# Will this change to a Trainium2 kernel pass its check?

The kernel runs 3 model parts in a row (loftr, citri, dsdec) on the 8 cores of one Trainium2 chip. It is written with Tile and Bass and kept as a source tree under src/, which a build step joins into one file. The check builds it, runs it in the instruction-level simulator with the race detector on, and compares the outputs with a reference. The source before the change passes.

## The change

~~~diff
--- a/src/common/exchange.py
+++ b/src/common/exchange.py
@@ -7,6 +7,13 @@
             cc.wait_inc(recv, inc, acquire=[dst])
         return cc.last_trigger
 GATHER = dict(repeat="R p f -> S p R f")
+def probe(k, i, sem, value):
+    pool = k.nc.gpsimd
+    for arm in pool.switch_core_id(n=CHIP_ARMS):
+        pool.wait_ge(sem, value)
+        pool.remote_sem_update(remote_sem=getattr(k.pair, f"dbg{i}"), local_sem=getattr(k.sent, f"dbg{i}"), **target(arm, arm.logical % 8 ^ 1))
+    pool.wait_ge(getattr(k.sent, f"dbg{i}"), 16)
+    pool.wait_ge(getattr(k.pair, f"dbg{i}"), 16)
 def to_partner(k, ready, dst, src, there, credit=None, more=None):
     pool = k.nc.gpsimd
     for arm in pool.switch_core_id(n=CHIP_ARMS):
--- a/src/common/kernel.py
+++ b/src/common/kernel.py
@@ -19,7 +19,7 @@
         self.ring = [tc.alloc_semaphore(f"ring{i}") for i in range(RING)]
         self.go = tc.alloc_semaphore("go")
         self.small, self.fin, self.mark = sems("small", SMALL), sems("fin", SECTIONS), sems("mark", MARKS)
-        self.far, self.sent, self.own = sems("far", ROWS, fresh=True), sems("sent", ROWS + " pair"), sems("own", "y0 y1")
-        self.pair = sems("pair", "credit h3 parts", fresh=True)
+        self.far, self.sent, self.own = sems("far", ROWS, fresh=True), sems("sent", ROWS + " pair dbg0 dbg1 dbg2 dbg3 dbg4"), sems("own", "y0 y1")
+        self.pair = sems("pair", "credit h3 parts dbg0 dbg1 dbg2 dbg3 dbg4", fresh=True)
         self.y1 = tc.nc.dram_tensor("y1_every", [1024, 1024], BF)
 
--- a/src/schedule.py
+++ b/src/schedule.py
@@ -3,7 +3,7 @@
 from src.citri import norm as norm2
 from src.citri import out as out2
 from src.citri import plan as plan2
-from src.common import consts, rows, stream
+from src.common import consts, exchange, rows, stream
 from src.common.kernel import START
 from src.common.sections import close, section, solo
 from src.dsdec import cache, context, final, latent, scores, vectors, weights
@@ -68,17 +68,22 @@
         wo, up, rest = load.weights(k, "w_o", "w_mup", "w_mdown")
         stream.run(k, plan1.WO, [wo, load3.cache(k, 0), *stream.pieces(up), load3.cache(k, 1), *stream.pieces(rest)])
         n = load2.taps(k, n)
-        n = conv.diagonals(k, n, range(8))
-        n = down.begin(k, n)
+        pool = n
         n = state.total(k, n)
+        exchange.probe(k, 0, k.pe, n.pe)
         n = query.mix(k, n)
         n = o = oproj.run(k, n)
+        exchange.probe(k, 1, k.pe, n.pe)
+        n2 = conv.diagonals(k, pool, range(8))
+        n2 = down.begin(k, n2)
+        n = n._replace(pool=n2.pool)
         late = []
         def more(n):
             late.extend((n.pe, ((0, 7, n.act - 1, 0),)))
             return cache.turned(k, n, 1, late[1])
         n = mlp.norm(k, n, *between(k, 0, (3, 4, 0, 0)), more)
         n = mlp.up(k, n)
+        exchange.probe(k, 2, k.pe, n.pe)
         n = cache.copied(k, n, 1, late[1], late[0], alone=True)
         vectors.vectors(k)
         n = vectors.turn(k, n)
@@ -87,11 +92,13 @@
         stream.run(k, plan2.WDOWN, load2.second(k, o.pe))
         stream.run(k, plan3.WUK, [load3.keys(k), *load3.queries(k)])
         down.bias(k)
+        exchange.probe(k, 3, k.pe, n.pe)
         n, ready = conv.edges(k, n)
         n = load2.columns(k, vectors.columns(k, n, 2), 3)
         n = conv.run(k, n, ready)
         c = n.pe
         n = norm2.bias(k, vectors.blank(k, n))
+        exchange.probe(k, 4, k.pe, c)
         k.nc.gpsimd.nop().then_inc(k.mark.begun, 1)
         pe, one, two = [], ((4, 6, n.act + 5, 0),), []
         def fill(i, n):
~~~

## Review

The change adds five probe handshakes on gpsimd and moves conv.diagonals and down.begin after oproj.run with the saved pool count. This read of src/schedule.py asks which counts n carries around the moved lines and which calls stand on gpsimd near the probes.

~~~text
$ cat -n src/schedule.py | sed -n '1,80p'
1	from src.citri import conv, down, gate, pair, up
2	from src.citri import load as load2
3	from src.citri import norm as norm2
4	from src.citri import out as out2
5	from src.citri import plan as plan2
6	from src.common import consts, rows, stream
7	from src.common.kernel import START
8	from src.common.sections import close, section, solo
9	from src.dsdec import cache, context, final, latent, scores, vectors, weights
10	from src.dsdec import down as down3
11	from src.dsdec import load as load3
12	from src.dsdec import mlp as mlp3
13	from src.dsdec import oproj as oproj3
14	from src.dsdec import plan as plan3
15	from src.dsdec import query as query3
16	from src.loftr import kv, load, mlp, norm, oproj, out, query, state
17	from src.loftr import plan as plan1
18	def first(k):
19	    with section(k, "state", "01234567", plan1.STATE, ("state", 4, "ssend")):
20	        load.start(k)
21	        n = consts.fixed(k, START)
22	        n = kv.counts(k, state.blank(k, n))
23	        k.nc.tensor.wait_ge(k.dve, 1)
24	        consts.warm(k, 3, 38)
25	        n = g = norm.gains(k, n)
26	        consts.warm(k, 3, 8)
27	        n = s = norm.stats(k, n, 0)
28	        n = r = norm.rows(k, n, 0, s.act)
29	        consts.warm(k, 3, 24)
30	        n, ready = norm.blocks(k, n, 0, r.pe, g.act)
31	        n = s = norm.stats(k, n, 1)
32	        n = p = kv.first(k, n, 0, ready)
33	        n = u = norm.rows(k, n, 1, s.act)
34	        n = m = kv.low(k, n, 0, p.pe)
35	        n, ready = norm.blocks(k, n, 1, u.pe, g.act)
36	        n = e = kv.power(k, n, 0, m.dve)
37	        k.nc.tensor.wait_ge(k.pool, 3)
38	        n = p = kv.second(k, n, 0, ready)
39	        n = m = kv.low(k, n, 1, p.pe)
40	        n = kv.keys(k, n, 0, e.act)
41	        n = p = kv.first(k, n, 1)
42	        n = e = kv.power(k, n, 1, m.dve)
43	        n = kv.values(k, n, 0, p.pe)
44	        n = p = kv.second(k, n, 1)
45	        f = n
46	        n = kv.keys(k, n, 1, e.act)
47	        n = kv.values(k, n, 1, p.pe)
48	        consts.warm(k, 5, 4)
49	        kv.state(k, f, 0, k.mark.state)
50	        n = kv.state(k, n, 1, k.mark.state)
51	        n = query.project(k, n)
52	        n = load.columns(k, n)
53	        n = oproj.begin(k, n)
54	        n = consts.means(k, n)
55	        close(k, n, "state")
56	    return n
57	def between(k, b, bank):
58	    before = []
59	    def wait(n):
60	        before.append(n.pe)
61	        return cache.turned(k, n, b, (bank,))
62	    return wait, lambda n: cache.copied(k, n, b, (bank,), before[0], alone=True)
63	def second(k, n):
64	    a = k.a
65	    with section(k, "dense", "4567", plan1.DENSE + plan2.DENSE, ("begun", 1, "h3 y0r"), ("norm3", 1, "wup", "0123")):
66	        k.nc.sync.wait_ge(k.dve, n.dve)
67	        n = mlp.bias(k, n)
68	        wo, up, rest = load.weights(k, "w_o", "w_mup", "w_mdown")
69	        stream.run(k, plan1.WO, [wo, load3.cache(k, 0), *stream.pieces(up), load3.cache(k, 1), *stream.pieces(rest)])
70	        n = load2.taps(k, n)
71	        n = conv.diagonals(k, n, range(8))
72	        n = down.begin(k, n)
73	        n = state.total(k, n)
74	        n = query.mix(k, n)
75	        n = o = oproj.run(k, n)
76	        late = []
77	        def more(n):
78	            late.extend((n.pe, ((0, 7, n.act - 1, 0),)))
79	            return cache.turned(k, n, 1, late[1])
80	        n = mlp.norm(k, n, *between(k, 0, (3, 4, 0, 0)), more)
~~~

The read showed that n carries at least the fields pe, act and dve, that the section dense holds conv.diagonals at line 71 and down.begin at line 72, and that mlp.norm follows at line 80. This read of lines 81 to 150 asks what follows probes 2, 3 and 4 and where gpsimd is named.

~~~text
$ cat -n src/schedule.py | sed -n '81,150p'
81	        n = mlp.up(k, n)
82	        n = cache.copied(k, n, 1, late[1], late[0], alone=True)
83	        vectors.vectors(k)
84	        n = vectors.turn(k, n)
85	        n = mlp.down(k, n)
86	        stream.run(k, plan2.WUP, [*load2.up(k), *(load3.cache(k, b) for b in range(2, 4))])
87	        stream.run(k, plan2.WDOWN, load2.second(k, o.pe))
88	        stream.run(k, plan3.WUK, [load3.keys(k), *load3.queries(k)])
89	        down.bias(k)
90	        n, ready = conv.edges(k, n)
91	        n = load2.columns(k, vectors.columns(k, n, 2), 3)
92	        n = conv.run(k, n, ready)
93	        c = n.pe
94	        n = norm2.bias(k, vectors.blank(k, n))
95	        k.nc.gpsimd.nop().then_inc(k.mark.begun, 1)
96	        pe, one, two = [], ((4, 6, n.act + 5, 0),), []
97	        def fill(i, n):
98	            pe.append(n.pe)
99	            if i == 0:
100	                return out.copy(k, out.turn(k, n), n.pe + 2, (0,))
101	            if i == 1:
102	                return cache.turned(k, n, 2, one)
103	            if i == 2:
104	                n = cache.copied(k, n, 2, one, pe[1], alone=True)
105	                two.append((7, 4, 0, n.dve))
106	                return n
107	            k.nc.scalar.wait_ge(k.act, n.act)
108	            k.nc.scalar.nop().then_inc(k.mark.norm3, 1)
109	            k.nc.scalar.preload_act_table_set("gelu_apprx_tanh_and_others")
110	            return out.copy(k, cache.turned(k, n, 3, two), pe[0] + 2, (1, 2))
111	        n = norm2.run(k, n, c, fill)
112	        k.nc.vector.wait_ge(k.dve, n.dve)
113	        k.nc.vector.nop().then_inc(k.mark.h3, 1)
114	        k.nc.scalar.wait_ge(k.act, n.act)
115	        k.nc.scalar.nop().then_inc(k.mark.y0r, 1)
116	        close(k, n, "dense")
117	    k.tc.no_sync_barrier()
118	    return n, pe[3], two
119	def half(k, n, pe, two):
120	    with section(k, "pair", "01237", plan2.PAIR, ("gate", 3, "e2s psend", "45")):
121	        n = vectors.pad(k, n, k.a.wgate)
122	        dve = n.dve
123	        n = cache.copied(k, n, 3, two, pe)
124	        n = up.run(k, n, True, dve)
125	        n = vectors.gains(k, n, k.a.wq3, 0, 384, *(stream.landed(k, plan3.WQ + i) for i in range(stream.PIECES)))
126	        before = n.act
127	        stream.behind(k, 1)
128	        stream.run(k, plan2.WEX, [load2.excite(k)])
129	        load3.latent(k)
130	        n = up.run(k, n, False, free=[before - 3 + b for b in range(4)], between=down.rows(k, n, before))
131	        n = n._replace(pe=n.pe + 1)
132	        n = gate.sums(k, n, k.mark.gate)
133	        m, act = n, n.act
134	        n = down.partial(k, n, range(1), act)
135	        n = gate.squeeze(k, n, k.mark.gate)
136	        n = vectors.gains(k, n, k.a.wkv, 0, 72, (k.small.latent, 16))
137	        n = down.partial(k, n, range(1, 8), act)
138	        close(k, n, "pair")
139	    return n
140	def third(k, n):
141	    a = k.a
142	    with section(k, "gate", "01234567", plan3.GATE, ("kvs", 1, "kvs"), ("qs", 2, "qs y1r")):
143	        stream.behind(k, 2)
144	        stream.run(k, plan3.LAT[4], load3.third(k))
145	        t = cache.turn_keys(k, n, 5)
146	        n = gate.excite(k, t, lambda n: cache.copy_keys(k, n, 5, t.pe))
147	        n = down.own(k, n, range(5))
148	        n = gate.forward(k, n)
149	        n = q = query3.project(k, n)
150	        n = query3.absorb(k, n, q, k.mark.qs, k.mark.kvs)
~~~

The lines of schedule.py seen so far do not show how a remote update reaches a partner or how the semaphores are made. This read of src/common/exchange.py asks what target, the local_sem and the existing wait shapes look like.

~~~text
$ cat -n src/common/exchange.py | sed -n '1,70p'
1	from src.common.cores import CHIP_ARMS, engines, target
2	EVERY = [list(range(8))]
3	def broadcast(tc, *moves):
4	    with tc.collective(replica_groups=EVERY, shared_outs=[dst for dst, _, _ in moves], sems=len(moves)) as cc:
5	        incs = [cc.remote_dma_broadcast_einops(dst, src, remote_sem=recv, **pattern) for (dst, src, pattern), recv in zip(moves, cc.sems)]
6	        for (dst, _, _), recv, inc in zip(moves, cc.sems, incs):
7	            cc.wait_inc(recv, inc, acquire=[dst])
8	        return cc.last_trigger
9	GATHER = dict(repeat="R p f -> S p R f")
10	def to_partner(k, ready, dst, src, there, credit=None, more=None):
11	    pool = k.nc.gpsimd
12	    for arm in pool.switch_core_id(n=CHIP_ARMS):
13	        other = target(arm, arm.logical % 8 ^ 1)
14	        assert engines(arm, arm.logical % 8 ^ 1) == 16
15	        for sem, value in ready:
16	            pool.wait_ge(sem, value)
17	        pool.remote_dma(dst, src, remote_sem=there, local_sem=k.sent.pair, **other)
18	        if credit:
19	            pool.remote_sem_update(remote_sem=credit, local_sem=k.sent.pair, **other)
20	        if more:
21	            more(arm)
~~~

The semaphore lists that the change extends stand in src/common/kernel.py. This read asks what sems does with fresh=True, how many semaphores are allocated there and what n holds.

~~~text
$ cat -n src/common/kernel.py | sed -n '1,60p'
1	from collections import namedtuple
2	from types import SimpleNamespace
3	from src.common.arena import Arena
4	from src.common.ops import BF
5	Counts = namedtuple("Counts", "pe act dve pool")
6	START = Counts(0, 0, 0, 0)
7	RING = 8
8	SMALL = "gains taps citri dsdec edge x0 x1 loftr keys values latent bdown"
9	SECTIONS = "state dense pair gate attend project mlp final"
10	MARKS = "begun keep0 keep1 norm3 state gate kvs qs mixs os hid3 pair y0 y0r y1r h3 parts rows1 y1 out0 out1 out2 out3"
11	ROWS = "y0 y1 fs"
12	class Kernel:
13	    def __init__(self, tc, ins, outs):
14	        def sems(kind, names, **options):
15	            return SimpleNamespace(**{n: tc.alloc_semaphore(f"{kind}_{n}", **options) for n in names.split()})
16	        self.tc, self.nc, self.ins, self.outs = tc, tc.nc, ins, outs
17	        self.a = Arena(tc.nc)
18	        self.pe, self.act, self.dve, self.pool = (tc.alloc_semaphore(f"at_{n}") for n in Counts._fields)
19	        self.ring = [tc.alloc_semaphore(f"ring{i}") for i in range(RING)]
20	        self.go = tc.alloc_semaphore("go")
21	        self.small, self.fin, self.mark = sems("small", SMALL), sems("fin", SECTIONS), sems("mark", MARKS)
22	        self.far, self.sent, self.own = sems("far", ROWS, fresh=True), sems("sent", ROWS + " pair"), sems("own", "y0 y1")
23	        self.pair = sems("pair", "credit h3 parts", fresh=True)
24	        self.y1 = tc.nc.dram_tensor("y1_every", [1024, 1024], BF)
~~~

exchange.py lines 17 to 19 use k.sent.pair as local semaphore, kernel.py lines 22 and 23 show fresh=True for far and pair only, and schedule.py line 95 puts the begun increment on gpsimd ahead of norm2.run. Which lines of src/ name gpsimd, k.pool, mark.begun or the pool count?

~~~text
$ grep -rnE 'gpsimd|k\.pool|pool=|n\.pool|\.begun|"begun' src
src/citri/down.py:10:    k.nc.gpsimd.memset(a.pat[:, 0:6], 1.0).then_inc(k.pool, 1)
src/citri/down.py:11:    k.nc.gpsimd.memset(a.pat[:, 6:7], 128.0).then_inc(k.pool, 1)
src/citri/down.py:12:    k.nc.gpsimd.memset(a.pat[:, 7:14], 0.0).then_inc(k.pool, 1)
src/citri/down.py:13:    return n._replace(pool=n.pool + 3)
src/citri/gate.py:11:    nc.gpsimd.wait_ge(k.pool, n.pool)
src/citri/gate.py:12:    nc.gpsimd.tensor_copy(a.e2s[:, X].rearrange("p (b c) -> p b c", b=4), a.y0o[:, :, NEXT]).then_inc(mark, 1)
src/citri/conv.py:6:    k.nc.gpsimd.wait_ge(k.act, n.act)
src/citri/conv.py:9:        k.nc.gpsimd.affine_select(out=k.a.diag[:, b], in_=spread(taps, 2, 128), compare_op=OP.is_equal, fill=0.0, base=0,
src/citri/conv.py:10:                                  pattern=[[0, TAPS], [-1, 128]], channel_multiplier=1).then_inc(k.pool, 1)
src/citri/conv.py:11:    return n._replace(pool=n.pool + len(blocks))
src/citri/conv.py:15:    for engine, sem, h, (first, m, e) in ((nc.gpsimd, k.pool, 0, early), (nc.gpsimd, k.pool, 0, late), (nc.vector, k.dve, 1, early), (nc.gpsimd, k.pool, 1, late)):
src/citri/conv.py:21:        nc.gpsimd.tensor_copy(a.y0o[:, :, at:at + m], a.y0c[:, :, first:first + m]).then_inc(k.pool, 1)
src/citri/conv.py:23:    ready = (((k.pool, n.pool + 2),), ((k.pool, n.pool + 3), (k.dve, n.dve + 1)))
src/citri/conv.py:24:    return n._replace(dve=n.dve + 1, pool=n.pool + 5), ready
src/citri/pair.py:7:        k.nc.gpsimd.nop().then_inc(k.mark.pair, 1)
src/citri/pair.py:12:        k.nc.gpsimd.nop().then_inc(k.mark.parts, 1)
src/schedule.py:37:        k.nc.tensor.wait_ge(k.pool, 3)
src/schedule.py:65:    with section(k, "dense", "4567", plan1.DENSE + plan2.DENSE, ("begun", 1, "h3 y0r"), ("norm3", 1, "wup", "0123")):
src/schedule.py:95:        k.nc.gpsimd.nop().then_inc(k.mark.begun, 1)
src/schedule.py:222:        k.nc.gpsimd.nop().then_inc(k.mark.rows1, 1)
src/schedule.py:251:        k.nc.gpsimd.wait_ge(k.sent.pair, 48)
src/common/sections.py:8:    for engine, sem, count in ((k.nc.tensor, k.pe, n.pe), (k.nc.scalar, k.act, n.act), (k.nc.vector, k.dve, n.dve), (k.nc.gpsimd, k.pool, n.pool)):
src/common/stream.py:22:    k.nc.gpsimd.nop().then_inc(k.go, 1)
src/common/rows.py:4:    pool, rank = k.nc.gpsimd, arm.logical % 8
src/common/rows.py:12:    for arm in k.nc.gpsimd.switch_core_id(n=CHIP_ARMS):
src/common/rows.py:16:            k.nc.gpsimd.wait_ge(sem, engines(arm) * count)
src/common/consts.py:14:    nc.gpsimd.memset(a.ident[:], 0.0).then_inc(k.pool, 1)
src/common/consts.py:15:    nc.gpsimd.wait_ge(k.pool, n.pool + 1)
src/common/consts.py:16:    nc.gpsimd.affine_select(out=a.ident[:], in_=a.ident[:], compare_op=OP.not_equal, fill=1.0, base=0, pattern=[[-1, 128]], channel_multiplier=1).then_inc(k.pool, 1)
src/common/consts.py:17:    nc.gpsimd.memset(a.hT[:, :, NP:], 0.0).then_inc(k.pool, 1)
src/common/consts.py:18:    return n._replace(dve=n.dve + 8, pool=n.pool + 3)
src/common/exchange.py:11:    pool = k.nc.gpsimd
src/common/kernel.py:10:MARKS = "begun keep0 keep1 norm3 state gate kvs qs mixs os hid3 pair y0 y0r y1r h3 parts rows1 y1 out0 out1 out2 out3"
src/loftr/norm.py:8:    k.nc.tensor.wait_ge(k.pool, 2)
src/loftr/kv.py:24:    k.nc.gpsimd.wait_ge(k.small.edge, 16)
src/loftr/kv.py:26:        k.nc.gpsimd.tensor_copy(k.a.vv[:, t, 0:groups, 64:65], k.a.edge[:, t:t + 1].unsqueeze(1).broadcast_to([128, groups, 1])).then_inc(k.pool, 1)
src/loftr/kv.py:27:    return n._replace(pool=n.pool + 2)
src/loftr/kv.py:56:    for sem, value in ((k.dve, n.dve), (k.act, n.act), (k.pool, n.pool)):
src/loftr/state.py:5:    k.nc.gpsimd.memset(k.a.sn[:], 0.0).then_inc(k.pool, 1)
src/loftr/state.py:6:    k.nc.gpsimd.memset(k.a.sd[:], 0.0).then_inc(k.pool, 1)
(53 lines in all)
~~~

The grep shows conv.py lines 6 to 10 and down.py lines 10 to 12 as gpsimd work. Hazards: lost pool waits on diag and pat, the gpsimd queue blocking go (stream.py line 22) and begun, probe increments that may not reach 16 or race, the semaphore supply. How does lib/concourse define fresh semaphores, their limit and remote_sem_update?

~~~text
$ grep -rnE 'fresh|def remote_sem_update|def alloc_semaphore|[Oo]ut of semaphore|NUM_SEM|MAX_SEM|semaphores? (available|exhausted|left)|num_semaphores' lib/concourse
(library or docs, not printed)
~~~

The listing pointed to lib/concourse/tile_rust.pyi lines 734 to 749, for fresh semaphores; the limit was not shown. In src/common/stream.py line 22 gpsimd raises k.go: what waits for go there, and does run put work on the gpsimd queue?

~~~text
$ cat -n src/common/stream.py | sed -n '1,60p'
1	from src.common.kernel import RING
2	def run(k, first, loads):
3	    sp = k.nc.sync
4	    for i, (out, src, credits) in enumerate(loads, first):
5	        if i >= RING:
6	            sp.wait_ge(k.ring[i % RING], 16 * (i // RING))
7	        for sem, value in credits:
8	            sp.wait_ge(sem, value)
9	        sp.dma_start(out=out, in_=src).then_inc(k.ring[i % RING], 16)
10	PIECES = 4
11	def pieces(load):
12	    out, src, credits = load
13	    m = out.shape[1] // PIECES
14	    return [(out[:, i * m:i * m + m], src[:, i * m:i * m + m], () if i else credits) for i in range(PIECES)]
15	def landed(k, i):
16	    return k.ring[i % RING], 16 * (i // RING + 1)
17	def wait(engine, k, i, count=1):
18	    for j in range(count):
19	        engine.wait_ge(*landed(k, i + j))
20	def release(k):
21	    k.tc.no_sync_barrier()
22	    k.nc.gpsimd.nop().then_inc(k.go, 1)
23	    k.tc.no_sync_barrier()
24	def behind(k, i):
25	    k.nc.sync.wait_ge(k.go, i)
~~~

In stream.py the loads go to k.nc.sync (line 9), and gpsimd only raises go in release (line 22). The queue hazard remains for conv work. In src/citri/conv.py, which counts do diagonals, edges and run wait for, and does k.a.diag keep its pool guard?

~~~text
$ cat -n src/citri/conv.py | sed -n '1,60p'
1	from src.citri.config import CONV_N, FIRST, ORDER, OWN_IN, OWN_OUT, TAPS
2	from src.common.ops import OP, spread
3	from src.common.gemm import product
4	BANKS = (0, 1, 7)
5	def diagonals(k, n, blocks):
6	    k.nc.gpsimd.wait_ge(k.act, n.act)
7	    for b in blocks:
8	        taps = k.a.vc2[:, 0:88].rearrange("p (j b) -> p j b", b=8)[:, :, b]
9	        k.nc.gpsimd.affine_select(out=k.a.diag[:, b], in_=spread(taps, 2, 128), compare_op=OP.is_equal, fill=0.0, base=0,
10	                                  pattern=[[0, TAPS], [-1, 128]], channel_multiplier=1).then_inc(k.pool, 1)
11	    return n._replace(pool=n.pool + len(blocks))
12	def edges(k, n):
13	    nc, a = k.nc, k.a
14	    early, late = (128, 6, 2), (122, 6, 3)
15	    for engine, sem, h, (first, m, e) in ((nc.gpsimd, k.pool, 0, early), (nc.gpsimd, k.pool, 0, late), (nc.vector, k.dve, 1, early), (nc.gpsimd, k.pool, 1, late)):
16	        cols = a.y0c[:, 2 * h:2 * h + 2, first:first + m]
17	        engine.wait_ge(*((k.act, n.act) if h else (k.dve, n.dve)))
18	        engine.tensor_scalar(cols, cols, a.edge[:, e:e + 1], None, OP.mult).then_inc(sem, 1)
19	    at = 0
20	    for first, m in OWN_IN:
21	        nc.gpsimd.tensor_copy(a.y0o[:, :, at:at + m], a.y0c[:, :, first:first + m]).then_inc(k.pool, 1)
22	        at += m
23	    ready = (((k.pool, n.pool + 2),), ((k.pool, n.pool + 3), (k.dve, n.dve + 1)))
24	    return n._replace(dve=n.dve + 1, pool=n.pool + 5), ready
25	def run(k, n, ready):
26	    nc, a = k.nc, k.a
27	    for s, b in enumerate(ORDER):
28	        for sem, value in ready[s // 4] if s % 4 == 0 else ():
29	            nc.tensor.wait_ge(sem, value)
30	        out = a.f32(BANKS[s // 3])[:, (s % 3) * CONV_N:(s % 3 + 1) * CONV_N]
31	        ins = product(k, out, ((a.diag[:, b, j, :], a.y0c[:, b % 4, FIRST + j:FIRST + j + CONV_N]) for j in range(TAPS)))
32	        if s in (2, 5, 7):
33	            ins.then_inc(k.pe, 1)
34	            n = n._replace(pe=n.pe + 1)
35	    return n
36	def parts(a, i):
37	    out, at, m = [], 0, (3, 3, 2)[i]
38	    bank = a.f32(BANKS[i])[:, 0:m * CONV_N].rearrange("p (b c) -> p b c", b=m)
39	    for first, n in OWN_OUT:
40	        out.append((bank[:, :, first:first + n], slice(3 * i, 3 * i + m), slice(at, at + n), m))
41	        at += n
42	    return out
~~~

conv.py shows that run waits for k.pool at n.pool + 2 and that diagonals reads vc2 columns 0 to 88 after an act wait alone; diag is a.diag. The guard of the count stays, but vc2 and pat are now touched later. Which lines of src/ write or read vc2, pat and diag, and where are they placed?

~~~text
$ grep -rnE '\bvc2\b|\bpat\b|\bdiag\b' src
src/citri/down.py:10:    k.nc.gpsimd.memset(a.pat[:, 0:6], 1.0).then_inc(k.pool, 1)
src/citri/down.py:11:    k.nc.gpsimd.memset(a.pat[:, 6:7], 128.0).then_inc(k.pool, 1)
src/citri/down.py:12:    k.nc.gpsimd.memset(a.pat[:, 7:14], 0.0).then_inc(k.pool, 1)
src/citri/down.py:30:                nc.tensor.matmul(out[i], a.brow[:, i // 4, i % 4 * 128:i % 4 * 128 + 128], a.pat[:], start=i == 0, stop=False, skip_group_check=True)
src/citri/down.py:45:        bias = a.vc2[:, at:at + 1]
src/citri/norm.py:24:    return norms.scale(k, n, act, a.c2, a.rs3[:], a.h3, 128, a.vc2, [VEC["g_a"] + b for b in ORDER])
src/citri/norm.py:27:    bias = k.a.vc2[:, VEC["b_a"]:VEC["b_a"] + 8].rearrange("p (h q) -> p q h", h=2)
src/citri/gate.py:33:    nc.scalar.activation(out=a.sqb[:], in_=a.sq[:, 0:1], func=AF.Relu, scale=1 / 1024, bias=a.vc2[:, VEC["b_sq"]:VEC["b_sq"] + 1]).then_inc(k.act, 1)
src/citri/gate.py:45:    nc.vector.tensor_tensor(a.gl[:, 1, :], a.f32(4)[:, 0:8], a.vc2[:, VEC["b_ex"]:VEC["b_ex"] + 8], OP.add).then_inc(k.dve, 1)
src/citri/plan.py:3:    "ones10 vc2 diag wdown wsq vr3 vc3 csb cs turn ub mu2 c2 c2q rs3 pat qs qpad whose "
src/citri/plan.py:6:    "brow pat y0o gb2 h3 h3p hid2 vc2 wup wdown wsq ysb wgate latT3 vc3 wq3 wkv wex "
src/citri/conv.py:8:        taps = k.a.vc2[:, 0:88].rearrange("p (j b) -> p j b", b=8)[:, :, b]
src/citri/conv.py:9:        k.nc.gpsimd.affine_select(out=k.a.diag[:, b], in_=spread(taps, 2, 128), compare_op=OP.is_equal, fill=0.0, base=0,
src/citri/conv.py:31:        ins = product(k, out, ((a.diag[:, b, j, :], a.y0c[:, b % 4, FIRST + j:FIRST + j + CONV_N]) for j in range(TAPS)))
src/citri/up.py:21:            nc.vector.tensor_tensor(a.gb2[:, o:o + 1], out[:, 128:129], a.vc2[:, at:at + 1], OP.add).then_inc(k.dve, 1)
src/citri/load.py:15:    return consts.turn(k, n, k.a.vr2, 88, 7, k.a.vc2[:, 0:88])
src/citri/load.py:18:    n = consts.turn(k, n, k.a.vr2b, 49, bank, k.a.vc2[:, 88:137])
src/citri/load.py:20:    k.nc.scalar.mul(k.a.gl[:, 0, :], k.a.vc2[:, 129:137], 0.5).then_inc(k.act, 1)
src/common/arena.py:16:    ("vr1", [8, 128], BF), ("vr1b", [20, 128], BF), ("vc1", [128, 28], F32), ("vr2", [88, 128], BF), ("vr2b", [57, 128], BF), ("vc2", [128, 145], F32),
src/common/arena.py:31:    ("hid2", [128, 8, 2, 132], BF), ("pat", [128, 14], BF), ("precv", [128, 8, 128], BF), ("yT", [128, 8, 128], BF), ("ysb", [128, 8], BF),
src/common/arena.py:56:DIAG = [("diag", [128, 8, 11, 128], BF)]
src/common/arena.py:85:    g = put("diag", f, DIAG)
src/dsdec/plan.py:3:    "ident eps e2r sq sqb vc2 gl wex wuk x3f x3 x3q r3 r3c ones10 wq3 wkv qn qr turn wukT rot rotT lat4 lat5 latT4 latT5 wuv0 wdown hid2 precv yT y0o y1T "
~~~

vc2 columns 0 to 88 are written at load.py line 15, the other load.py write (line 18) starts at 88; diag is placed at arena.py line 85. Vc2 is closed for those lines. Who consumes begun, and what stands on gpsimd in the remainder of src/schedule.py with wait sent.pair 48 at line 251?

~~~text
$ cat -n src/schedule.py | sed -n '196,262p'
196	        consts.warm(k, 3, 24)
197	        close(k, n, "attend")
198	    return n
199	def run(k):
200	    a = k.a
201	    n = first(k)
202	    state.gather(k)
203	    n, *two = second(k, n)
204	    pair.norm(k, lambda arm: rows.arm_sends(k, arm, out.places(k), k.far.y0, k.sent.y0, ((k.mark.y0r, 1),)), *out.every(k), a.y0r[:])
205	    stream.release(k)
206	    with solo(k, "keep0", *out.every(k), a.y0r[:]):
207	        rows.keep(k, out.places(k), k.own.y0, (k.mark.y0r, 1))
208	        k.nc.sync.nop().then_inc(k.mark.keep0, 1)
209	    k.tc.no_sync_barrier()
210	    n = half(k, n, *two)
211	    gate.gather(k)
212	    stream.release(k)
213	    pair.parts(k, n)
214	    with solo(k, "y0", *out.every(k)):
215	        rows.landed(k, out.every(k), k.far.y0, 3, (k.own.y0, 48), k.mark.y0)
216	    rows.store(k, out.stores(k))
217	    n = third(k, n)
218	    query3.scatter(k)
219	    stream.release(k)
220	    with solo(k, "rows1", k.y1[:, :], a.y1r[:]):
221	        rows.send(k, (out2.places(k, k.y1), k.far.y1, k.sent.y1, ((k.mark.y1r, 1),)))
222	        k.nc.gpsimd.nop().then_inc(k.mark.rows1, 1)
223	    k.tc.no_sync_barrier()
224	    n = fourth(k, n)
225	    with solo(k, "keep1", k.y1[:, :], a.y1r[:]):
226	        rows.keep(k, out2.places(k, k.y1), k.own.y1, (k.mark.y1r, 1))
227	        k.nc.sync.nop().then_inc(k.mark.keep1, 1)
228	    k.tc.no_sync_barrier()
229	    oproj3.gather_mix(k)
230	    with section(k, "project", "34", plan3.PROJECT, ("os", 1, "os")):
231	        n = oproj3.oproj(k, n, k.mark.os)
232	        consts.warm(k, 3, 32)
233	        close(k, n, "project")
234	    oproj3.gather_o(k)
235	    stream.release(k)
236	    with section(k, "mlp", "2356", plan3.MLP, ("hid3", 1, "hid3")):
237	        stream.behind(k, 4)
238	        stream.run(k, plan3.WDOWN, load3.sixth(k))
239	        consts.warm(k, 6, 16)
240	        n = mlp3.norm(k, n)
241	        n = mlp3.gate(k, n, k.mark.hid3)
242	        consts.warm(k, 6, 24)
243	        close(k, n, "mlp")
244	    with solo(k, "y1", k.y1[:, :]):
245	        rows.landed(k, [k.y1[:, :]], k.far.y1, 2, (k.own.y1, 32), k.mark.y1)
246	    sent = mlp3.gather_hidden(k)
247	    rows.store(k, [(k.outs[1][:, :], k.y1[:, :])], sent, max_dma_last_dim=512)
248	    with section(k, "final", "01234", plan3.FINAL, *((f"out{q}", 1, f"y2r{q}") for q in range(4))):
249	        n = d = down3.down(k, n)
250	        final.send(k, d)
251	        k.nc.gpsimd.wait_ge(k.sent.pair, 48)
252	        consts.warm(k, 1, 30)
253	        n = final.total(k, n)
254	        close(k, n, "final")
255	    for q in range(4):
256	        k.nc.scalar.dma_start(out=k.outs[2][:, q * 512:q * 512 + 512], in_=k.a.y2r[q][:])
~~~

Those lines did not show who consumes begun; they show state.gather (line 202) ahead of second (line 203). The begun tuple of the section stands at line 65, printed in the first read. The saved pool is valid if state.total, query.mix and oproj.run leave pool unchanged and wait on no later pool value. Which gpsimd, pool or wait lines stand in src/loftr?

~~~text
$ grep -rnE 'pool|gpsimd|collective|broadcast\(|def (total|mix|run|gather|blank)|for sem, value|mark\.|wait_ge\(\*|begun' src/loftr
src/loftr/norm.py:8:    k.nc.tensor.wait_ge(k.pool, 2)
src/loftr/query.py:27:def mix(k, n):
src/loftr/kv.py:24:    k.nc.gpsimd.wait_ge(k.small.edge, 16)
src/loftr/kv.py:26:        k.nc.gpsimd.tensor_copy(k.a.vv[:, t, 0:groups, 64:65], k.a.edge[:, t:t + 1].unsqueeze(1).broadcast_to([128, groups, 1])).then_inc(k.pool, 1)
src/loftr/kv.py:27:    return n._replace(pool=n.pool + 2)
src/loftr/kv.py:56:    for sem, value in ((k.dve, n.dve), (k.act, n.act), (k.pool, n.pool)):
src/loftr/state.py:4:def blank(k, n):
src/loftr/state.py:5:    k.nc.gpsimd.memset(k.a.sn[:], 0.0).then_inc(k.pool, 1)
src/loftr/state.py:6:    k.nc.gpsimd.memset(k.a.sd[:], 0.0).then_inc(k.pool, 1)
src/loftr/state.py:7:    return n._replace(pool=n.pool + 2)
src/loftr/state.py:8:def gather(k):
src/loftr/state.py:9:    exchange.broadcast(k.tc, (k.a.sall[:], k.a.ssend[:].rearrange("p g c -> p (g c)"), exchange.GATHER))
src/loftr/state.py:10:def total(k, n):
src/loftr/oproj.py:16:def run(k, n):
~~~

The src/loftr lines show pool changes in kv.py line 27 and state.py line 7 alone, and state.total, query.mix and oproj.run have no pool line. Still open: whether one remote_sem_update raises both semaphores to 16 inside a section. What values wait on credit and sent.pair, and where are to_partner and remote_sem_update used?

~~~text
$ grep -rnE 'credit|sent\.|pair\.(h3|parts)|to_partner|remote_sem_update|def (section|solo)|tile_critical|tc\.(section|critical|collective)|getattr\(k\.mark' src
src/citri/down.py:67:    k.nc.vector.wait_ge(k.pair.parts, HALF)
src/citri/up.py:11:        nc.tensor.wait_ge(k.pair.h3, HALF)
src/citri/pair.py:6:        exchange.to_partner(k, ((k.mark.h3, 1),), k.a.h3p[:], k.a.h3[:], k.pair.h3, k.pair.credit, more)
src/citri/pair.py:11:        exchange.to_partner(k, ((k.pair.credit, HALF), (k.act, n.act), (k.dve, n.dve)), k.a.precv[:], k.a.psend[:], k.pair.parts)
src/schedule.py:204:    pair.norm(k, lambda arm: rows.arm_sends(k, arm, out.places(k), k.far.y0, k.sent.y0, ((k.mark.y0r, 1),)), *out.every(k), a.y0r[:])
src/schedule.py:213:    pair.parts(k, n)
src/schedule.py:221:        rows.send(k, (out2.places(k, k.y1), k.far.y1, k.sent.y1, ((k.mark.y1r, 1),)))
src/schedule.py:251:        k.nc.gpsimd.wait_ge(k.sent.pair, 48)
src/common/sections.py:2:def section(k, name, banks, names, *ready):
src/common/sections.py:3:    done = {(getattr(k.fin, name), CLOSERS): k.a.pick(names, banks)} | {(getattr(k.mark, m), value): k.a.pick(*what) for m, value, *what in ready}
src/common/sections.py:4:    return k.tc.tile_critical(name=name, done=done)
src/common/sections.py:5:def solo(k, mark, *tensors):
src/common/sections.py:6:    return k.tc.tile_critical(name=mark, done={(getattr(k.mark, mark), 1): list(tensors)})
src/common/stream.py:4:    for i, (out, src, credits) in enumerate(loads, first):
src/common/stream.py:7:        for sem, value in credits:
src/common/stream.py:12:    out, src, credits = load
src/common/stream.py:14:    return [(out[:, i * m:i * m + m], src[:, i * m:i * m + m], () if i else credits) for i in range(PIECES)]
src/common/exchange.py:4:    with tc.collective(replica_groups=EVERY, shared_outs=[dst for dst, _, _ in moves], sems=len(moves)) as cc:
src/common/exchange.py:10:def to_partner(k, ready, dst, src, there, credit=None, more=None):
src/common/exchange.py:17:        pool.remote_dma(dst, src, remote_sem=there, local_sem=k.sent.pair, **other)
src/common/exchange.py:18:        if credit:
src/common/exchange.py:19:            pool.remote_sem_update(remote_sem=credit, local_sem=k.sent.pair, **other)
src/common/kernel.py:23:        self.pair = sems("pair", "credit h3 parts", fresh=True)
src/dsdec/final.py:9:    rows.send(k, (places, k.far.fs, k.sent.fs, ((k.dve, n.dve),)), ends=((k.sent.y0, 3), (k.sent.y1, 2), (k.sent.fs, 1)))
src/dsdec/final.py:24:        copy(a.y2r[q][:], a.bf(q)[0:48, 0:512]).then_inc(getattr(k.mark, f"out{q}"), 1)
~~~

The last grep showed credit and h3 waiting for HALF (pair.py line 11, up.py line 11) and sent.pair waiting for 48 (schedule.py line 251) after the three operations of pair.py lines 6 and 11. HALF itself was not printed, so 16 per update remains likely. Does the changed kernel build, run and match the reference?

## Verdict

1. The change moves eight affine_selects and three memsets behind oproj.run and adds five partner handshakes on gpsimd.
2. Counts: state.total, query.mix and oproj.run have no pool line in src/loftr, so the saved pool count plus 8 (conv.py line 11) plus 3 (down.py line 13) is still exact.
3. diag: conv.py lines 23 and 29 make tensor wait for n.pool + 2, after both moved groups in gpsimd order. It was written earlier before, so its live span only shrinks; the arena neighbours were not opened. The reader of pat, down.py line 30, was not placed against a wait; likely after conv.run, and open.
4. vc2: diagonals reads columns 0 to 88; load.py line 15 writes these, and line 18 writes 88 to 137, so the later read meets no overwrite there.
5. Queue: each probe waits for an earlier pe count. Later gpsimd work in the section includes edges (after probe 3) and begun (after probe 4). The waiters of begun were read only as a done entry, sections.py line 3; a cycle is unlikely.
6. Weightiest risk: a probe waits for 16 on both semaphores. sent.pair 48 over two remote_dma and one update supports 16 locally; the remote value follows HALF, unprinted, likely 16. The semaphore limit also stays open. Each dbg semaphore has one probe, so no second increment meets its wait.
7. Both partners run the same probes in order, so the kernel likely passes.

Forecast: passes.

## The check

~~~text
tile_stack_loftr_citri_dsdec.py: 49 modules, 1756 lines
Relative error of output 0 in the simulator: 2.717e-03
Relative error of output 1 in the simulator: 4.004e-03
Relative error of output 2 in the simulator: 4.572e-03
1 passed
~~~

## What the pass rests on

The changed kernel passed, so the probes, HALF apart, and the moved counts hold. The count carried by n._replace(pool=n2.pool) feeds ready in conv.py line 23. What does close in src/common/sections.py wait for with n.pool, and would a count 11 lower be rejected there?

~~~text
$ cat -n src/common/sections.py | sed -n '1,30p'
1	CLOSERS = 4
2	def section(k, name, banks, names, *ready):
3	    done = {(getattr(k.fin, name), CLOSERS): k.a.pick(names, banks)} | {(getattr(k.mark, m), value): k.a.pick(*what) for m, value, *what in ready}
4	    return k.tc.tile_critical(name=name, done=done)
5	def solo(k, mark, *tensors):
6	    return k.tc.tile_critical(name=mark, done={(getattr(k.mark, mark), 1): list(tensors)})
7	def close(k, n, name):
8	    for engine, sem, count in ((k.nc.tensor, k.pe, n.pe), (k.nc.scalar, k.act, n.act), (k.nc.vector, k.dve, n.dve), (k.nc.gpsimd, k.pool, n.pool)):
9	        engine.wait_ge(sem, count)
10	        engine.nop().then_inc(getattr(k.fin, name), 1)
~~~

close makes gpsimd wait for k.pool at n.pool or more (sections.py lines 8 and 9), which a lower count still meets, so nothing in close rejects it. Where do lib/concourse files raise RaceCondition, and does it follow ordering or simulated time?

~~~text
$ grep -rnE 'class RaceCondition|RaceCondition\(|class SemaphoreRace|vector clock|happens.before' lib/concourse
(library or docs, not printed)
~~~

The listing pointed to lib/concourse/race_detector.pyi lines 41 and 42 for the race classes, without showing what raises them. This read of that file asks whether the detector judges an access pair by semaphore order or by the time at which the accesses meet.

~~~text
$ cat -n lib/concourse/race_detector.pyi | sed -n '1,60p'
(library or docs, not printed)
~~~

The file race_detector.pyi names a clock key and a packed completion proof, so the detector likely judges by order instead of time. The count handed back in schedule.py is the support of the change. Without it, does the detector report tensor reading diag or y0c in conv.run while gpsimd still has unordered writes?

The line n._replace(pool=n2.pool) carries 8 affine_selects and 3 memsets into the pool count. conv.py line 23 builds ready from it, and line 29 makes tensor wait for n.pool + 2 and n.pool + 3. Without the line these waits are 11 lower, so both can be met before the gpsimd edge multiplies of y0c. Tensor then reads diag and y0c unordered with the gpsimd writes, and the race detector should raise RaceCondition, likely on diag or y0c.

~~~diff
--- a/src/schedule.py
+++ b/src/schedule.py
@@ -76,7 +76,6 @@
         exchange.probe(k, 1, k.pe, n.pe)
         n2 = conv.diagonals(k, pool, range(8))
         n2 = down.begin(k, n2)
-        n = n._replace(pool=n2.pool)
         late = []
         def more(n):
             late.extend((n.pe, ((0, 7, n.act - 1, 0),)))
~~~

The build should succeed and the run should stop with RaceCondition, likely between a matmul of conv.run, conv.py line 31, and a gpsimd write of diag (line 9) or y0c (line 18).

~~~text
tile_stack_loftr_citri_dsdec.py: 49 modules, 1755 lines
E   concourse.bass_interp.WorkerFailure: Worker process crashed during simulation: 6 (exit code 1)
E   Worker 6 raised RuntimeError: Attempt to read data for sbuf tensor timed_kernel/turn_110 (id: 23) accessed memory that's uninitialized [len(self.mem_ids) = 161]
E   caused by RuntimeError: in instruction I-2022: OpDebugInfo(OpDebugInfoData { op_name: None, tensorizer_id: None, filename: Some("tile_stack_loftr_citri_dsdec.py"), lineno: Some(906), bass_funcname: Some("dsdec_vectors__turn"), kernel_name: Some("test_tile_stack_loftr_citri_dsdec:timed_kernel"), 
1 failed
~~~

## Why

In src/schedule.py conv.diagonals starts from the saved count, and n._replace(pool=n2.pool) hands on a k.pool count that includes 8 affine_selects on diag and 3 memsets on pat. With that line the kernel passed; with only that line removed, worker 6 (core 5) stopped on an uninitialized read of turn in vectors.turn. That function takes n with the low count; likely a wait on k.pool was met too early there, but its lines are not printed, and the runs neither isolate the wait nor test the probes separately. The verdict held; the forecast for the removal slipped in expecting a RaceCondition in conv.run, since vectors.turn takes n before conv.edges and conv.run. In these runs the kernel passed when the pool count handed on included all 11 increments and failed when it omitted them.

Read before the verdict: src/schedule.py:1-80, src/schedule.py:81-150, src/common/exchange.py:1-70, src/common/kernel.py:1-60, src/common/stream.py:1-60, src/citri/conv.py:1-60, src/schedule.py:196-262.
